# Will this change to a Trainium2 kernel pass its check?

The kernel runs 3 model parts in a row (pythia1b, helium, granmoe) on the 8 cores of one Trainium2 chip. It is written with Tile and Bass and kept as a source tree under src/, which a build step joins into one file. The check builds it, runs it in the instruction-level simulator with the race detector on, and compares the outputs with a reference. The source before the change passes.

## The change

~~~diff
--- a/src/common/exchange.py
+++ b/src/common/exchange.py
@@ -62,4 +62,20 @@
     return name, [(_slot(k.a[rows]), k.a[piece][:, n, :])], after
 def _slot(rows):
     return lambda rank: rows[:, rank * OWN : (rank + 1) * OWN]
+def beacon(k, name, order, *after):
+    sems = [k.tc.alloc_semaphore(f"beacon_{name}_{r}") for r in range(CORES)]
+    for arm in k.pool.switch_core_id(n=NODE_CORES):
+        rank = arm.logical % CORES
+        root = PhysicalAddress.from_phys(logical_to_physical_core_id(arm.logical - rank))
+        mask = get_dma_mask_from_physical(arm.pa.phys, root.phys)
+        mask &= -mask
+        for mark in after:
+            k.pool.wait_ge(mark.sem, mark.value)
+        k.pool.remote_sem_update(sems[rank], k.beacon_sent, root.pnc, root.rid, mask)
+        if rank:
+            for r in range(CORES):
+                k.pool.sem_inc(sems[r], 1)
+    for r in order:
+        k.pool.wait_ge(sems[r], 1)
+        k.pool.nop()
 
--- a/src/schedule.py
+++ b/src/schedule.py
@@ -44,6 +44,8 @@
     k.stream.feed(g_load.projections(k) + g_load.past(k, "k_past", "k_past"))
     prompt.front(k)
     prompt.projections(k)
+    k.beacon_sent = k.tc.alloc_semaphore("beacon_sent")
+    exchange.beacon(k, "m1", (4, 0, 1, 5, 2, 6, 3, 7), k.k_filled)
     up = h_load.up_low(k) + h_load.up_high(k)
     k.stream.feed(h_load.gate(k) + up[:1], k.k_filled)
     prompt.attention_and_up(k)
@@ -52,8 +54,10 @@
     second.up_first_half(k, second.EARLY)
     prompt.down_second_half(k)
     exchange.scatter_parts(k, "part_b", "send_b", "recv_b", *k.parts_b)
+    exchange.beacon(k, "m2", (4, 0, 1, 5, 2, 6, 3, 7))
     second.turn_keys(k)
     exchange.signal(k, "turned", k.keys_read)
+    exchange.beacon(k, "arrb", (4, 0, 1, 5, 2, 6, 3, 7), exchange.arrival(k, "part_b"))
     k.stream.feed(up[1:2], arrival(k, "part_b"), exchange.sent(k, "part_b"))
     prepare.repeat_keys(k)
     k.folded_b = finish.fold(k, 1, "b", 4)
@@ -61,12 +65,14 @@
     second.up_first_half(k, second.LATE)
     k.stream.feed(up[2:] + h_load.down(k), arrival(k, "y"), exchange.sent(k, "y"), k.up_done)
     second.down_first_half(k)
+    exchange.beacon(k, "arry", (4, 0, 1, 5, 2, 6, 3, 7), exchange.arrival(k, "y"))
     exchange.scatter_parts(k, "part_a", "send_a", "recv_a", *k.parts_a)
     k.stream.feed(g_load.past(k, "v_past", "v_stage") + g_load.output(k), arrival(k, "part_a"), exchange.sent(k, "part_a"))
 def layer_two(k):
     h_body.gate_and_up(k)
     exchange.to_root(k, [exchange.rows_job(k, "rows_b", "piece_b", "rows_b", k.piece_b[1], arrival(k, "part_a"))])
     exchange.signal(k, "gated", k.gate_up_done)
+    exchange.beacon(k, "gated2", (4, 0, 1, 5, 2, 6, 3, 7))
     h_body.down_first(k)
     exchange.gather(k, "x", k.a["send_x"], k.a["recv_x"], k.shared, k.parts_cleared)
     h_body.down_lane(k, 0)
@@ -77,6 +83,7 @@
     exchange.scatter_lane(k, "part_h1", "send_h", 1, "recv_h1", *k.parts_h)
     k.piece_a = rows_from_tiles(k, "own_a", "piece_a", 3, "act", k.folded_a)
     exchange.to_root(k, [exchange.rows_job(k, "rows_a", "piece_a", "rows_a", k.piece_a[1])])
+    exchange.beacon(k, "arrx", (4, 0, 1, 5, 2, 6, 3, 7), arrival(k, "x"))
 def layer_three(k):
     g_body.decode(k)
     z = ("z", [(lambda rank: k.a["recv_z"][:, rank, :], k.a["g_part"])], (k.part_z,))
~~~

## Review

The change adds a function beacon to src/common/exchange.py and six calls to it in src/schedule.py. How are the existing signals, arrivals and remote semaphore updates built in exchange.py, and which names does the file import?

~~~text
$ cat -n src/common/exchange.py | sed -n '1,70p'
1	from concourse.libnrt import PhysicalAddress
2	from concourse.replica_groups import get_dma_mask_from_physical, logical_to_physical_core_id
3	from src.common.order import Mark
4	from src.common.shapes import CORES, OWN
5	NODE_CORES, ALL_ENGINES = 128, 16
6	class Port:
7	    def __init__(self, k, name):
8	        self.arrived, self.sent = (k.tc.alloc_semaphore(f"{kind}_{name}") for kind in ("arrived", "sent"))
9	        self.total, self.own = 0, k.pool.remote_dma_broadcast_local_sem_inc
10	def _open(k, name, after):
11	    port = k.ports[name] = Port(k, name)
12	    k.hold(k.pool, *after)
13	    return port
14	def _send(k, name, out, in_, after, **pattern):
15	    port = _open(k, name, after)
16	    inst = k.pool.remote_dma_broadcast_einops(out, in_, port.arrived, port.sent, **pattern)
17	    port.total = inst.ins.remote_sem_inc()
18	def to_root(k, jobs):
19	    ports = [Port(k, name) for name, _, _ in jobs]
20	    for arm in k.pool.switch_core_id(n=NODE_CORES):
21	        rank = arm.logical % CORES
22	        root = PhysicalAddress.from_phys(logical_to_physical_core_id(arm.logical - rank))
23	        mask = get_dma_mask_from_physical(arm.pa.phys, root.phys)
24	        for port, (_, transfers, after) in zip(ports, jobs):
25	            for mark in after:
26	                k.pool.wait_ge(mark.sem, mark.value)
27	            for to, source in transfers:
28	                k.pool.remote_dma(to(rank), source, port.arrived, port.sent, root.pnc, root.rid, mask)
29	            if rank:
30	                k.pool.sem_inc(port.arrived, sum(_engines(r) for r in range(CORES)) * len(transfers))
31	            if _engines(rank) < ALL_ENGINES:
32	                k.pool.sem_inc(port.sent, (ALL_ENGINES - _engines(rank)) * len(transfers))
33	        assert mask.bit_count() == _engines(rank)
34	    for port, (name, transfers, _) in zip(ports, jobs):
35	        port.total, port.own = sum(_engines(r) for r in range(CORES)) * len(transfers), ALL_ENGINES * len(transfers)
36	        k.ports[name] = port
37	def all_sent(k):
38	    for name in k.ports:
39	        k.hold(k.pool, sent(k, name))
40	def _engines(rank):
41	    return ALL_ENGINES if rank < CORES // 2 else 8
42	def arrival(k, name):
43	    return Mark(k.ports[name].arrived, k.ports[name].total, None)
44	def sent(k, name):
45	    return Mark(k.ports[name].sent, k.ports[name].own, None)
46	def signal(k, name, *after):
47	    port = _open(k, name, after)
48	    inst = k.pool.remote_sem_update_broadcast(port.arrived, port.sent)
49	    port.total = inst.ins.remote_sem_inc()
50	def flat(ap):
51	    return ap.rearrange("p a b -> p (a b)")
52	def scatter_parts(k, name, send, recv, *after):
53	    _send(k, name, k.a[recv], flat(k.a[send]), after, rearrange="R p (S f) -> S p R f")
54	def scatter_lane(k, name, send, lane, recv, *after):
55	    tiles = k.a[send].rearrange("p (i j) t -> p j i t", j=2)[:, lane]
56	    _send(k, name, k.a[recv], tiles, after, rearrange="R p S t -> S p R t")
57	def gather(k, name, mine, every, *after):
58	    _send(k, name, every, mine, after, repeat="R p f -> S p R f")
59	def rows_job(k, name, piece, rows, *after):
60	    return name, [(_slot(k.a[rows][:, n]), k.a[piece][:, n, :]) for n in range(2)], after
61	def half_rows_job(k, name, piece, n, rows, *after):
62	    return name, [(_slot(k.a[rows]), k.a[piece][:, n, :])], after
63	def _slot(rows):
64	    return lambda rank: rows[:, rank * OWN : (rank + 1) * OWN]
~~~

The lines showed that signal and to_root use Port objects, that to_root has the arm pattern which beacon copies, and that the file already imports PhysicalAddress and both address helpers. Where do the beacon calls stand among the Pool sends and waits in schedule.py, and are exchange and arrival both names there?

~~~text
$ cat -n src/schedule.py | sed -n '1,80p'
1	from src.common import consts, exchange, store, vectors
2	from src.common.exchange import arrival
3	from src.common.fold import rows_from_tiles
4	from src.granmoe import body as g_body
5	from src.granmoe import finish as g_finish
6	from src.granmoe import load as g_load
7	from src.granmoe import prepare, project
8	from src.helium import body as h_body
9	from src.helium import load as h_load
10	from src.pythia1b import finish, load, prompt, second
11	def run(k):
12	    with k.open("constants", ends=("pool",)):
13	        consts.emit(k)
14	        prepare.constants(k)
15	    with k.open("stack") as section:
16	        layer_one(k)
17	        layer_two(k)
18	        layer_three(k)
19	        section.finish("w_o w_down", k.down_a_done)
20	        section.finish("x w_v w_q w_k h_a h_m", k.up_done)
21	        section.finish("w_gate", k.gate_up_done)
22	        store.rows_landed(k, section, "rows_b", "rows_b", exchange.sent(k, "part_h1"))
23	        section.finish("rows_a", k.piece_a[1])
24	    store.prompt_rows(k, 1, "rows_b")
25	    with k.open("rows") as section:
26	        store.rows_landed(k, section, "rows_a", "rows_a")
27	    store.prompt_rows(k, 0, "rows_a")
28	    with k.open("final"):
29	        g_finish.fold(k, 1)
30	        exchange.all_sent(k)
31	    store.decoded(k)
32	    for n in range(2):
33	        with k.open(f"last{n}") as section:
34	            store.rows_landed(k, section, f"rows_h{n}", f"rows_h{n}")
35	        store.helium_rows(k, n)
36	def layer_one(k):
37	    for sp_half, act_half in zip(load.prompt(k, 0), load.prompt(k, 1)):
38	        k.stream.load(k.sp, *sp_half)
39	        k.stream.load(k.act, *act_half)
40	    vectors.load_gains(k)
41	    vectors.load_small(k)
42	    k.stream.feed(load.projections(k) + load.up(k) + load.out(k))
43	    vectors.load_rest(k)
44	    k.stream.feed(g_load.projections(k) + g_load.past(k, "k_past", "k_past"))
45	    prompt.front(k)
46	    prompt.projections(k)
47	    up = h_load.up_low(k) + h_load.up_high(k)
48	    k.stream.feed(h_load.gate(k) + up[:1], k.k_filled)
49	    prompt.attention_and_up(k)
50	    k.hold(k.pool, k.softmax_done)
51	    project.clear(k)
52	    second.up_first_half(k, second.EARLY)
53	    prompt.down_second_half(k)
54	    exchange.scatter_parts(k, "part_b", "send_b", "recv_b", *k.parts_b)
55	    second.turn_keys(k)
56	    exchange.signal(k, "turned", k.keys_read)
57	    k.stream.feed(up[1:2], arrival(k, "part_b"), exchange.sent(k, "part_b"))
58	    prepare.repeat_keys(k)
59	    k.folded_b = finish.fold(k, 1, "b", 4)
60	    exchange.gather(k, "y", exchange.flat(k.a["own_b"]), k.a["recv_y"], k.folded_b, arrival(k, "turned"))
61	    second.up_first_half(k, second.LATE)
62	    k.stream.feed(up[2:] + h_load.down(k), arrival(k, "y"), exchange.sent(k, "y"), k.up_done)
63	    second.down_first_half(k)
64	    exchange.scatter_parts(k, "part_a", "send_a", "recv_a", *k.parts_a)
65	    k.stream.feed(g_load.past(k, "v_past", "v_stage") + g_load.output(k), arrival(k, "part_a"), exchange.sent(k, "part_a"))
66	def layer_two(k):
67	    h_body.gate_and_up(k)
68	    exchange.to_root(k, [exchange.rows_job(k, "rows_b", "piece_b", "rows_b", k.piece_b[1], arrival(k, "part_a"))])
69	    exchange.signal(k, "gated", k.gate_up_done)
70	    h_body.down_first(k)
71	    exchange.gather(k, "x", k.a["send_x"], k.a["recv_x"], k.shared, k.parts_cleared)
72	    h_body.down_lane(k, 0)
73	    exchange.scatter_lane(k, "part_h0", "send_h", 0, "recv_h0", *k.parts_h, arrival(k, "gated"))
74	    k.values_made = [prepare.sort_values(k, engine, lane) for engine, lane in (("dve", 0), ("dve", 1), ("act", 2))]
75	    h_body.down_lane(k, 1)
76	    k.values_made.append(prepare.sort_values(k, "act", 3))
77	    exchange.scatter_lane(k, "part_h1", "send_h", 1, "recv_h1", *k.parts_h)
78	    k.piece_a = rows_from_tiles(k, "own_a", "piece_a", 3, "act", k.folded_a)
79	    exchange.to_root(k, [exchange.rows_job(k, "rows_a", "piece_a", "rows_a", k.piece_a[1])])
80	def layer_three(k):
~~~

Both exchange and arrival are names in schedule.py; m1 would follow prompt.projections, m2 the part_b scatter, arrb the turned signal, arry the second.down_first_half call, gated2 the gated signal and arrx the rows_a send. The lines show the order of sends but not the library rules behind them. Where in lib/concourse are remote_sem_update, switch_core_id and the semaphore allocation defined, which decide the increments and the number of semaphores that a beacon needs?

~~~text
$ grep -rnE 'def (remote_sem_update|remote_sem_update_broadcast|switch_core_id|alloc_semaphore|remote_dma|wait_ge|sem_inc|nop|remote_sem_inc|get_dma_mask_from_physical)\b' lib/concourse
(library or docs, not printed)
~~~

The earlier grep put Tile's alloc_semaphore at tile_rust.pyi:734, which k.tc likely reaches. The diff has six beacon sites and beacon_sent, so 49 new ids. What does it say about a semaphore's lifetime and clearing, given the 49 that the change allocates?

~~~text
$ cat -n lib/concourse/tile_rust.pyi | sed -n '680,759p'
(library or docs, not printed)
~~~

According to tile_rust.pyi, the closing context clears and gives back a semaphore from alloc_semaphore, unless free_semaphores inside a critical section did so earlier; whether a beacon_sent that is never waited for is accepted remains open. The earlier grep pointed to tile.py:1217 for remote_sem_update. Which lines of tile.py state checks on semaphores, increments and end-of-kernel clears?

~~~text
$ grep -rnE '(unwaited|in flight|still (be )?running|not been waited|has to wait|must wait|nobody waits|no wait|clears? (them|it|the sem)|single-engine|one per engine|per engine).*' lib/concourse/tile.py
(library or docs, not printed)
~~~

An end check could raise for a DMA increment that was never waited for. Where is that check made?

~~~text
$ grep -rnE 'check_outstanding_dma|outstanding_dma|def .*outstanding|unwaited|check_end|never waited|still in flight' lib/concourse
(library or docs, not printed)
~~~

The grep pointed to bass_interp.py:5491 for the end check. Does it fail for any unwaited local increment, or accept one that a later send on the same ring proves?

~~~text
$ cat -n lib/concourse/bass_interp.py | sed -n '5472,5520p'
(library or docs, not printed)
~~~

Also open: the increment that one remote update makes, whether a one-lane mask is accepted, and the semaphore at the end. Which lines of the interpreter and the stubs handle remote updates, the engine mask and the outstanding records?

~~~text
$ grep -rnE 'check_no_outstanding|outstanding_(rdma|sem|incr)|def (finish|on_program_end|end_of_(sim|program)|check_.*(end|increments|quiesce))|RemoteSemUpdate|dma_engine_mask.*(subset|legal|allowed|bit|must)' lib/concourse
(library or docs, not printed)
~~~

The end check is in the race detector and speaks of increments that no engine waited for; the grep pointed to race_detector.pyi:302. Do the stubs around it say whether a later waited send on the same ring counts as knowledge of beacon_sent?

~~~text
$ cat -n lib/concourse/race_detector.pyi | sed -n '240,312p'
(library or docs, not printed)
~~~

The grep of tile.py pointed to line 646 and the class text on point-to-point masks and local_sem. What does one update add per engine, and what does the class say of a local semaphore that no instruction waits on?

~~~text
$ cat -n lib/concourse/tile.py | sed -n '625,704p'
(library or docs, not printed)
~~~

Whether a one-lane mask is legal is still open, as is the count per update. Do library kernels call remote_sem_update with one engine, and wait for one?

~~~text
$ grep -rnE '& -|remote_sem_update\(|one engine|single engine|one-engine|first engine' lib/concourse/kernels
(library or docs, not printed)
~~~

The last lines showed library kernels using one-engine masks, one with a wait target of 1, and the collective class text in tile.py wants the last wait on a slot passed as local_sem= to execute; the stubs did not say whether a later send on the same ring replaces it. Does the end check or the clear reject beacon_sent?

## Verdict

1. The change adds six beacons. Each core sends a one-engine update to its root, cores other than the root raise their own copies, and Pool waits for each count to reach 1.
2. Arrival counts: sems are new for each beacon and indexed by rank. The mask is one bit, and library kernels use the same form, one of them with a wait target of 1. Closed by the added lines and those uses.
3. Deadlock: arrb waits for part_b, sent at schedule.py:54; arry for y, sent at line 60; arrx for x, sent at line 71. Each send precedes its beacon on Pool. m1 waits for k_filled, whose inputs were not read, so a cycle is unlikely but not excluded.
4. Semaphores: 6 * 8 + 1 = 49 new ids against the 256 on the core, of which some are reserved. The existing total was not counted, so this stays open.
5. Local completions weigh most. Existing ports end in all_sent (exchange.py:37-39), which walks k.ports. beacon_sent is outside k.ports, and the diff adds no wait for it. The simulator's end check, where check_outstanding_dma is on, covers DMA increments that no engine of the core waited for, and Tile clears a semaphore from alloc_semaphore at close unless free_semaphores did so earlier. Later sends on the same ring could prove completion, but no line settled that for this check. Likely a semaphore race on beacon_sent.

Forecast: semaphore race.

## The check

~~~text
tile_stack_pythia1b_helium_granmoe.py: 42 modules, 1474 lines
E   concourse.bass_interp.WorkerRaceCondition: Worker process crashed during simulation: 2 (exit code 1), 3 (exit code 1), 4 (exit code 1), 5 (exit code 1), 6 (exit code 1), 8 (exit code 1)
E   Worker 2 raised bass_rust.SemaphoreRace: Pool (I-13498) clears semaphore 118:beacon_sent from 6 to 0 but is not ordered after these increments of it, which may then land after it:
E     Pool (I-720) (incremented it to 1)
E     Pool (I-2574) (incremented it to 2)
E     Pool (I-3863) (incremented it to 3)
E     Pool (I-5532) (incremented it to 4)
E     Pool (I-8029) (incremented it to 5)
E     Pool (I-10113) (incremented it to 6)
E   (The other workers' errors are in this exception's `raised`, and on stderr.)
1 failed
~~~

## Finding the cause

The check answered that the clear rejects beacon_sent: semaphore 118 goes from 6 to 0 while increments 1 to 6 on Pool are unordered with it. Do the other crashed workers in check.log name the same semaphore, or does any of them name another error?

~~~text
$ grep -rnE 'SemaphoreRace|RaceCondition|clears semaphore|Error' check.log
30:bass_rust.SemaphoreRace: Pool (I-13498) clears semaphore 118:beacon_sent from 6 to 0 but is not ordered after these increments of it, which may then land after it:
50:bass_rust.SemaphoreRace: Pool (I-13498) clears semaphore 118:beacon_sent from 6 to 0 but is not ordered after these increments of it, which may then land after it:
70:bass_rust.SemaphoreRace: Pool (I-13498) clears semaphore 118:beacon_sent from 6 to 0 but is not ordered after these increments of it, which may then land after it:
90:bass_rust.SemaphoreRace: Pool (I-13498) clears semaphore 118:beacon_sent from 6 to 0 but is not ordered after these increments of it, which may then land after it:
110:bass_rust.SemaphoreRace: Pool (I-13498) clears semaphore 118:beacon_sent from 6 to 0 but is not ordered after these increments of it, which may then land after it:
130:bass_rust.SemaphoreRace: Pool (I-13498) clears semaphore 118:beacon_sent from 6 to 0 but is not ordered after these increments of it, which may then land after it:
150:E   concourse.bass_interp.WorkerRaceCondition: Worker process crashed during simulation: 2 (exit code 1), 3 (exit code 1), 4 (exit code 1), 5 (exit code 1), 6 (exit code 1), 8 (exit code 1)
151:E   Worker 2 raised bass_rust.SemaphoreRace: Pool (I-13498) clears semaphore 118:beacon_sent from 6 to 0 but is not ordered after these increments of it, which may then land after it:
~~~

A wait that covers all six increments could order the clear after them. On which lines of src/ do beacon_sent, beacon and all_sent now stand, so that the wait can be added once?

~~~text
$ grep -rnE 'beacon|all_sent|k\.hold\(k\.pool, sent' src
src/schedule.py:30:        exchange.all_sent(k)
src/schedule.py:47:    k.beacon_sent = k.tc.alloc_semaphore("beacon_sent")
src/schedule.py:48:    exchange.beacon(k, "m1", (4, 0, 1, 5, 2, 6, 3, 7), k.k_filled)
src/schedule.py:57:    exchange.beacon(k, "m2", (4, 0, 1, 5, 2, 6, 3, 7))
src/schedule.py:60:    exchange.beacon(k, "arrb", (4, 0, 1, 5, 2, 6, 3, 7), exchange.arrival(k, "part_b"))
src/schedule.py:68:    exchange.beacon(k, "arry", (4, 0, 1, 5, 2, 6, 3, 7), exchange.arrival(k, "y"))
src/schedule.py:75:    exchange.beacon(k, "gated2", (4, 0, 1, 5, 2, 6, 3, 7))
src/schedule.py:86:    exchange.beacon(k, "arrx", (4, 0, 1, 5, 2, 6, 3, 7), arrival(k, "x"))
src/common/exchange.py:37:def all_sent(k):
src/common/exchange.py:39:        k.hold(k.pool, sent(k, name))
src/common/exchange.py:65:def beacon(k, name, order, *after):
src/common/exchange.py:66:    sems = [k.tc.alloc_semaphore(f"beacon_{name}_{r}") for r in range(CORES)]
src/common/exchange.py:74:        k.pool.remote_sem_update(sems[rank], k.beacon_sent, root.pnc, root.rid, mask)
~~~

Each of the six SemaphoreRace reports in check.log names the clear of semaphore 118, beacon_sent, from 6 to 0, and none of the printed lines names another error. The grep put the six beacon calls, the sole allocation and all_sent at fixed lines. Does one Pool wait for the full count in all_sent order the clear?

The message names beacon_sent, semaphore 118, which Pool clears from 6 to 0 without an order after its six increments. src/schedule.py:47 allocates it, and src/common/exchange.py:74 hands it to each remote_sem_update as the local completion semaphore. Each one-bit mask gives one increment per beacon, and the six beacon calls in schedule.py (lines 48, 57, 60, 68, 75, 86) make the 6. The waits added in beacon are for the marks passed to it (k.k_filled for m1, arrivals for arrb, arry and arrx) and for sems, while all_sent at exchange.py:37-39 waits for the sent semaphores in k.ports. beacon_sent is in no Port, so no wait orders those DMA increments before Tile's clear at the close of the context. The use in exchange.py:74 without a final wait sets off the race.

~~~diff
--- a/src/common/exchange.py
+++ b/src/common/exchange.py
@@ -37,6 +37,7 @@
 def all_sent(k):
     for name in k.ports:
         k.hold(k.pool, sent(k, name))
+    k.pool.wait_ge(k.beacon_sent, k.beacons)
 def _engines(rank):
     return ALL_ENGINES if rank < CORES // 2 else 8
 def arrival(k, name):
@@ -64,6 +65,7 @@
     return lambda rank: rows[:, rank * OWN : (rank + 1) * OWN]
 def beacon(k, name, order, *after):
     sems = [k.tc.alloc_semaphore(f"beacon_{name}_{r}") for r in range(CORES)]
+    k.beacons += 1
     for arm in k.pool.switch_core_id(n=NODE_CORES):
         rank = arm.logical % CORES
         root = PhysicalAddress.from_phys(logical_to_physical_core_id(arm.logical - rank))
--- a/src/schedule.py
+++ b/src/schedule.py
@@ -44,7 +44,7 @@
     k.stream.feed(g_load.projections(k) + g_load.past(k, "k_past", "k_past"))
     prompt.front(k)
     prompt.projections(k)
-    k.beacon_sent = k.tc.alloc_semaphore("beacon_sent")
+    k.beacon_sent, k.beacons = k.tc.alloc_semaphore("beacon_sent"), 0
     exchange.beacon(k, "m1", (4, 0, 1, 5, 2, 6, 3, 7), k.k_filled)
     up = h_load.up_low(k) + h_load.up_high(k)
     k.stream.feed(h_load.gate(k) + up[:1], k.k_filled)
~~~

The check likely passes. Pool waits in the final section until beacon_sent reaches 6, the full total of the core's six updates, so the clear follows each increment. Cores 0 and 6, whose workers did not raise before the end of the run, likely behave the same.

~~~text
tile_stack_pythia1b_helium_granmoe.py: 42 modules, 1476 lines
Relative error of output 0 in the simulator: 4.123e-03
Relative error of output 1 in the simulator: 4.886e-03
Relative error of output 2 in the simulator: 4.886e-03
1 passed
~~~

The fix was run again with one part left out at a time (lines of the changed kernel):
- src/common/exchange.py:40: needed; without it: E   concourse.bass_interp.WorkerRaceCondition: Worker process crashed during simulation: 2 (exit code 1), 3 (exit code 1), 4 (exit code 1), 5 (exit code 1), 6 (exit code 1), 7 (exit code 1), 8 (exit c
- src/common/exchange.py:67: needed; without it: E   concourse.bass_interp.WorkerRaceCondition: Worker process crashed during simulation: 2 (exit code 1), 3 (exit code 1), 4 (exit code 1), 5 (exit code 1), 6 (exit code 1), 7 (exit code 1)
- src/schedule.py:47: needed; without it: E   AttributeError: 'common_kit__Kit' object has no attribute 'beacons'

## Why

In the changed kernel, src/common/exchange.py:74 hands beacon_sent to each remote_sem_update as its local semaphore, and the six beacon calls in src/schedule.py raise it to 6. all_sent waits for the sent semaphores of the ports in k.ports, and beacon_sent is not among them. The run ended in a SemaphoreRace: Pool clears semaphore 118, beacon_sent, from 6 to 0 without being ordered after its six increments. With a Pool wait for k.beacons at the end of all_sent, the kernel passed. Leaving out that wait, or the line that counts the beacons, brought back a WorkerRaceCondition; the printed messages do not name the semaphore. In these runs, the kernel passed where all_sent waited for the full count of each local semaphore handed to a send or update, and failed where beacon_sent lacked that wait.

Read before the verdict: src/common/exchange.py:1-70, src/schedule.py:1-80, lib/concourse/tile_rust.pyi:680-759, lib/concourse/bass_interp.py:5472-5520, lib/concourse/race_detector.pyi:240-312, lib/concourse/tile.py:625-704.
